# Will this change to a Trainium2 kernel pass its check?

The kernel runs 4 model parts in a row (lintf, samvit, mingru, tinystar) on the 8 cores of one Trainium2 chip. It is written with Tile and Bass and kept as a source tree under src/, which a build step joins into one file. The check builds it, runs it in the instruction-level simulator with the race detector on, and compares the outputs with a reference. The source before the change passes.

## The change

~~~diff
--- a/src/schedule.py
+++ b/src/schedule.py
@@ -83,8 +83,9 @@
             m_mlp.early(p, y1)
             part = rest.down(1)
             t_keys.turn(p, range(5, 12), (3, 4, 5, 6))
+            t_query.empty(p)
             y2, q1 = m_mlp.stage(p, trail, lambda: l_mlp.share(p, 1, side, part))
-            t_query.prepare(p, pieces.here)
+            norm.roots(p)
             q, k, hT = t_query.stage(p, y2)
             outs = [(slots.by_fours(p.gathered[name]), lambda rank, name=name: t("m." + name)) for name in ("y1", "y2")]
             mT = t_attend.stage(p, q, k, hT, lambda: exchange.to_first(p, "y1y2", outs, [y1, m_mlp.output(p)]))
--- a/src/tinystar/query.py
+++ b/src/tinystar/query.py
@@ -1,6 +1,5 @@
 from src.common.isa import ALU
 from src.common.mm import bias_col, bias_row, chain, cols_by, rows_by
-from src.common.norm import roots
 from src.common.thin import layer_norm, over_rows, tile, view
 from src.common.vectors import columns
 from src.tinystar import config as C
@@ -15,10 +14,8 @@
     pool.tensor_copy(t("t.swap")[:, 64:128], t("ident")[:, 0:64])
     p.voids = pool.memset(t("t.void"), C.VOID)
     p.prepared = pool.after(p.stream.mark("t.pick")).tensor_copy(t("t.sel"), t("t.pick"))
-def prepare(p, free):
-    pool, t = p.pool.after(free), p.t
-    roots(p)
-    p.zeros = pool.memset(t("t.qq"), 0.0)
+def empty(p):
+    p.zeros = p.pool.memset(p.t("t.qq"), 0.0)
 def norm(p, out, x, xb, order, gain, bias, ready, x_ready=None):
     t, cols = p.t, p.t("t.cols")
     room = [t("t.c")[:, 0 : x.shape[1], :], t("t.sq")[:, 0 : x.shape[1], :], t("t.cg"), t("t.root")]
~~~

## Review

The diff moves the memset of t.qq from prepare, gated on pieces.here, to empty, which is called before m_mlp.stage and carries no such gate. In src/schedule.py, where does pieces come from, and is norm imported there?

~~~text
$ cat -n src/schedule.py | sed -n '1,80p'
1	from contextlib import ExitStack
2	from src.common import consts, exchange, norm, outputs, slots, warm
3	from src.common.isa import ALU, FN
4	from src.common.program import Program
5	from src.lintf import attend as l_attend
6	from src.lintf import loads as l_loads
7	from src.lintf import mix as l_mix
8	from src.lintf import mlp as l_mlp
9	from src.lintf import plan as l_plan
10	from src.mingru import config as m_config
11	from src.mingru import loads as m_loads
12	from src.mingru import mlp as m_mlp
13	from src.mingru import plan as m_plan
14	from src.mingru import scan as m_scan
15	from src.mingru import windows as m_windows
16	from src.samvit import attend as s_attend
17	from src.samvit import loads as s_loads
18	from src.samvit import mlp as s_mlp
19	from src.samvit import plan as s_plan
20	from src.samvit import scores as s_scores
21	from src.tinystar import attend as t_attend
22	from src.tinystar import keys as t_keys
23	from src.tinystar import loads as t_loads
24	from src.tinystar import mlp as t_mlp
25	from src.tinystar import plan as t_plan
26	from src.tinystar import query as t_query
27	from src.tinystar import total as t_total
28	PLAN = [*consts.PLAN, *slots.PLAN, *l_plan.PLAN, *s_plan.PLAN, *m_plan.PLAN, *t_plan.PLAN]
29	def fill(p, core):
30	    s_small, s_weights = s_loads.batches(p, core)
31	    m_small, gates, m_wo, m_mlp_weights = m_loads.batches(p)
32	    t_small, keys, values, t_first, t_late = t_loads.batches(p, core)
33	    for small in (s_small, m_small, t_small):
34	        p.stream.park(small)
35	    for batches in (s_weights, gates, keys, m_wo, m_mlp_weights, t_first, values, t_late):
36	        p.stream.add(batches)
37	def run(tc, ins, outs):
38	    with ExitStack() as stack, tc.manual_schedule():
39	        p = Program(tc, ins, outs, PLAN, stack)
40	        t, nc = p.t, p.nc
41	        p.stream.add(l_loads.batches(p))
42	        side = nc.vector.snap(nc.vector.partition_id() // 4)
43	        p.gathered = slots.gathered(p)
44	        with p.section("stack"):
45	            p.stream.through("l.rows2")
46	            core = nc.sync.partition_id()
47	            fill(p, core)
48	            norm.roots(p)
49	            consts.make(p)
50	            nc.gpsimd.remote_dma_hostgen_rebase()
51	            k, mine = l_attend.stage(p)
52	            states = exchange.gather(p, "states", t("l.states"), t("l.mine").rearrange("p j f -> p (j f)"), mine)
53	            s_attend.empty(p)
54	            p.stream.unpark("s.vec", "s.rows")
55	            p.stream.through("l.down1", after=states.here)
56	            part, rest = l_mlp.stage(p, l_mix.stage(p, k, states), lambda: s_attend.ahead(p), lambda: s_attend.prepare(p))
57	            norm.roots(p)
58	            send = l_mlp.share(p, 0, side, part)
59	            (rows,) = exchange.swap(p, send)
60	            p.stream.through("s.up2", after=rows.here)
61	            qk, v = s_attend.stage(p, l_mlp.output(p, 0, [rows.there, send[-1]]))
62	            folds = m_windows.prepare(p)
63	            mT = s_scores.stage(p, qk, v)
64	            (heads,) = exchange.swap(p, ("heads", t("s.other"), t("s.mT").rearrange("p j r -> p (j r)"), mT))
65	            p.stream.through("t.kn1", after=heads.here)
66	            s_mlp.early(p, mT)
67	            halves, tails = s_mlp.stage(p, heads, rest)
68	            p.stream.through("m.wo", after=halves.here)
69	            ready = m_windows.ahead(p)
70	            piece = m_windows.stage(p, folds, ready, halves.there)
71	            p.act.engine.preload_act_table(FN.Silu)
72	            pieces = exchange.gather(p, "pieces", t("m.pieces"), t("m.piece").rearrange("p k r -> p (k r)"), piece)
73	            p.stream.through("m.up", after=pieces.here)
74	            y1 = m_windows.rows(p, tails.there)
75	            t_query.ahead(p)
76	            p.dve.after(p.stream.mark("t.vec")).tensor_scalar(t("t.eighth"), t("t.rows")[0:2, :], 0.125, None, ALU.mult)
77	            rest.down(0)
78	            t_keys.turn(p, range(0, 5), (4, 5, 6, 7))
79	            g = m_scan.stage(p, pieces, ready)
80	            norm.roots(p)
~~~

src/schedule.py line 2 imports norm, so norm.roots resolves, and line 72 makes pieces by exchange.gather. The name that lost its gate is t.qq, and its placement was not shown. In which lines of src/ is t.qq placed, written and read, and who uses p.zeros?

~~~text
$ grep -rnE 't\.qq|p\.zeros|"qq"|def roots|roots\(p\)|query\.prepare|\.here\b' src
src/tinystar/query.py:20:    roots(p)
src/tinystar/query.py:21:    p.zeros = pool.memset(t("t.qq"), 0.0)
src/tinystar/query.py:42:            dst, part = t("t.qq")[lo : lo + 64, :, first : first + 6], src[lo : lo + 64, :, :].rearrange("p k r -> p r k")
src/tinystar/query.py:43:            marks.append(p.act.after(s, p.zeros).copy(dst, part) if src is swapped else p.dve.after(s, p.zeros).tensor_copy(dst, part))
src/tinystar/plan.py:46:        ("t.qq", (128, 12, 32), BF16),
src/tinystar/loads.py:18:    out = np.zeros((8, 12, 96), np.float32)
src/tinystar/attend.py:14:            lane.quiet.matmul(pair[out, half, 0:384], t("t.qq")[lo : lo + 64, b, :], t("t.kT")[lo : lo + 64, b, :, :].rearrange("p i n -> p (i n)"), start=True, stop=True)
src/samvit/mlp.py:53:    roots(p)
src/schedule.py:48:            norm.roots(p)
src/schedule.py:55:            p.stream.through("l.down1", after=states.here)
src/schedule.py:57:            norm.roots(p)
src/schedule.py:60:            p.stream.through("s.up2", after=rows.here)
src/schedule.py:65:            p.stream.through("t.kn1", after=heads.here)
src/schedule.py:68:            p.stream.through("m.wo", after=halves.here)
src/schedule.py:73:            p.stream.through("m.up", after=pieces.here)
src/schedule.py:80:            norm.roots(p)
src/schedule.py:82:            p.stream.through("m.down", after=trail.here)
src/schedule.py:87:            t_query.prepare(p, pieces.here)
src/schedule.py:97:                p.foreign.append((h2s.here.sem, h2s.here.count, p.gathered[name]))
src/common/norm.py:3:def roots(p):
src/common/exchange.py:9:        self.here, self.there = here, there
src/mingru/mlp.py:28:    p.stream.through("t.wq1", after=far.here)
src/mingru/mlp.py:45:    p.stream.through("t.down", after=swapped.here)
~~~

The list puts t.qq at src/tinystar/plan.py line 46 as BF16 of (128, 12, 32), written at src/tinystar/query.py lines 21 and 43, read at src/tinystar/attend.py line 14. At which place does plan.py put t.qq, and which tensors does that place take over from?

~~~text
$ cat -n src/tinystar/plan.py | sed -n '1,70p'
1	from src.common.arena import pack
2	from src.common.isa import BF16, F32
3	FIRST, A, M, S = "l_attend", "t_attend", "t_mlp", "t_sum"
4	PLAN = [
5	    *pack("const", 4608, ("s_attend", S), [
6	        ("t.cols", (128, 40), F32),
7	        ("t.tall", (39, 128), BF16),
8	        ("t.sel", (12, 96), BF16),
9	        ("t.swap", (128, 128), BF16),
10	    ]),
11	    *pack("const", 15616, (FIRST, S), [
12	        ("t.rows", (4, 768), BF16),
13	        ("t.eighth", (2, 768), BF16),
14	        ("t.pick", (12, 96), F32),
15	        ("t.void", (1, 63), BF16),
16	    ]),
17	    *pack("w4", 0, (FIRST, A), [("t.kn", (128, 12, 6, 64), BF16)]),
18	    *pack("w4", 9216, ("m_mlp", A), [("t.vn", (128, 12, 6, 64), BF16)]),
19	    *pack("w4", 18432, ("s_mlp", A), [("t.kT", (128, 12, 3, 128), BF16)]),
20	    *pack("w1", 36864, ("m_scan", A), [
21	        ("t.wq", (128, 6, 768), BF16),
22	        ("t.wk", (128, 6, 2, 64), BF16),
23	        ("t.wv", (128, 6, 64), BF16),
24	    ]),
25	    *pack("w2", 20480, ("m_scan", S), [
26	        ("t.wo", (128, 6, 768), BF16),
27	        ("t.up", (128, 6, 384), BF16),
28	        ("t.down", (128, 3, 768), BF16),
29	    ]),
30	    *pack("act", 2048, (A, S), [
31	        ("t.c", (128, 6, 12), F32),
32	        ("t.sq", (128, 6, 12), BF16),
33	        ("t.cg", (128, 6, 12), F32),
34	        ("t.root", (128, 12), F32),
35	        ("t.hT", (128, 6, 12), BF16),
36	        ("t.xb", (128, 6, 12), BF16),
37	        ("t.qT", (128, 6, 12), BF16),
38	        ("t.vnew", (12, 64), BF16),
39	        ("t.top", (128, 3), F32),
40	        ("t.tot", (128, 3), F32),
41	        ("t.inv", (128, 3), F32),
42	        ("t.mT", (128, 6, 12), BF16),
43	        ("t.h2T", (128, 6, 12), BF16),
44	    ]),
45	    *pack("act", 4096, (A, S), [
46	        ("t.qq", (128, 12, 32), BF16),
47	        ("t.mix", (128, 3, 64), BF16),
48	        ("t.x1", (12, 768), BF16),
49	        ("t.hid", (128, 3, 96), BF16),
50	        ("t.res", (128, 6, 12), F32),
51	    ]),
52	    *pack("w2", 0, (A, S), [
53	        ("t.pr", (128, 3, 2, 384), BF16),
54	        ("t.prT", (128, 3, 6, 128), BF16),
55	    ]),
56	    *pack("w2", 9216, (M, S), [
57	        ("t.part", (96, 768), BF16),
58	        ("t.y", (96, 96), BF16),
59	    ]),
60	]
~~~

plan.py line 45 packs t.qq first in region act at 4096 for stages A to S, and 12*32 BF16 is 768 bytes per partition, so bytes 4096 to 4864 if packing starts there. Which other packs lie in region act, at which offsets and for which stages?

~~~text
$ grep -rnE 'pack\("act"|\("act"|def pack|^STAGES|"act":|m_mlp", |^[A-Z, ]+ = "[a-z_]+"' src
src/tinystar/plan.py:3:FIRST, A, M, S = "l_attend", "t_attend", "t_mlp", "t_sum"
src/tinystar/plan.py:18:    *pack("w4", 9216, ("m_mlp", A), [("t.vn", (128, 12, 6, 64), BF16)]),
src/tinystar/plan.py:30:    *pack("act", 2048, (A, S), [
src/tinystar/plan.py:45:    *pack("act", 4096, (A, S), [
src/samvit/plan.py:3:FIRST, A, M = "l_attend", "s_attend", "s_mlp"
src/samvit/plan.py:23:    *pack("act", 0, (A, M), [
src/samvit/plan.py:27:    *pack("act", 4096, (A, M), [
src/samvit/plan.py:36:    *pack("act", 11392, (A, A), [
src/samvit/plan.py:40:    *pack("act", 11392, (M, M), [
src/common/arena.py:3:STAGES = ("l_attend", "l_mlp", "s_attend", "s_mlp", "m_scan", "m_gates", "m_mlp", "t_attend", "t_mlp", "t_sum")
src/common/arena.py:11:    "act": 22528,
src/common/arena.py:18:def pack(region, start, span, items):
src/common/consts.py:4:FIRST, LAST = "l_attend", "t_sum"
src/mingru/plan.py:3:FIRST, A, G, M, T = "l_attend", "m_scan", "m_gates", "m_mlp", "t_attend"
src/mingru/plan.py:24:    *pack("act", 0, (A, T), [("m.y1", (64, 768), BF16)]),
src/mingru/plan.py:25:    *pack("act", 2048, (A, M), [
src/mingru/plan.py:32:    *pack("act", 5120, (A, M), [
src/mingru/plan.py:40:    *pack("act", 12288, (A, T), [
src/lintf/plan.py:3:A, M, SAMVIT = "l_attend", "l_mlp", "s_mlp"
src/lintf/plan.py:28:    *pack("act", 0, (A, M), [
~~~

The other act packs are in tinystar, samvit, mingru and lintf plans; those of mingru at 2048 and 5120 end at m_mlp, the stage that runs after the moved memset. Which tensors lie in these two packs, and do they reach bytes 4096 to 4864?

~~~text
$ cat -n src/mingru/plan.py | sed -n '1,60p'
1	from src.common.arena import pack
2	from src.common.isa import BF16, F32
3	FIRST, A, G, M, T = "l_attend", "m_scan", "m_gates", "m_mlp", "t_attend"
4	PLAN = [
5	    *pack("const", 1024, ("s_attend", M), [
6	        ("m.tall", (6, 128), BF16),
7	        ("m.wide", (1, 512), BF16),
8	        ("m.rows", (1, 512), BF16),
9	        ("m.cols", (128, 15), F32),
10	        ("m.fold", (128, 64), BF16),
11	        ("m.order", (64, 40), BF16),
12	    ]),
13	    *pack("w3", 0, (FIRST, M), [
14	        ("m.wy", (128, 4, 128), BF16),
15	        ("m.wu", (128, 4, 128), BF16),
16	        ("m.wf", (128, 4, 128), BF16),
17	        ("m.wo", (128, 8, 512), BF16),
18	    ]),
19	    *pack("w1", 0, ("m_scan", M), [
20	        ("m.gate", (128, 4, 768), BF16),
21	        ("m.up", (128, 4, 768), BF16),
22	    ]),
23	    *pack("w2", 14336, ("m_scan", M), [("m.down", (128, 6, 512), BF16)]),
24	    *pack("act", 0, (A, T), [("m.y1", (64, 768), BF16)]),
25	    *pack("act", 2048, (A, M), [
26	        ("m.xq", (128, 4, 40), BF16),
27	        ("m.sq", (128, 4, 40), BF16),
28	        ("m.xg", (128, 4, 40), F32),
29	        ("m.root", (128, 40), F32),
30	        ("m.piece", (128, 4, 40), BF16),
31	    ]),
32	    *pack("act", 5120, (A, M), [
33	        ("m.th", (128, 320), F32),
34	        ("m.keep", (128, 320), F32),
35	        ("m.feed", (128, 320), F32),
36	        ("m.trail", (128, 320), F32),
37	        ("m.side", (128, 320), F32),
38	        ("m.g", (128, 8, 40), BF16),
39	    ]),
40	    *pack("act", 12288, (A, T), [
41	        ("m.sg", (128, 6, 80), F32),
42	        ("m.hid", (128, 6, 80), BF16),
43	        ("m.pT", (128, 4, 40), BF16),
44	        ("m.yT", (128, 4, 40), BF16),
45	        ("m.y2", (40, 512), BF16),
46	    ]),
47	]
~~~

mingru's pack at 2048 sums 320+320+640+160+320 = 1760 bytes, ending at 3808, and the next begins at 5120, so neither reaches 4096 to 4864 by those sizes. samvit's pack at 4096 for A to M is still open, as the prior tenant. Which tensors and sizes are in it?

~~~text
$ cat -n src/samvit/plan.py | sed -n '1,60p'
1	from src.common.arena import pack
2	from src.common.isa import BF16, F32
3	FIRST, A, M = "l_attend", "s_attend", "s_mlp"
4	PLAN = [
5	    *pack("const", 7360, (FIRST, M), [
6	        ("s.wide", (4, 768), BF16),
7	        ("s.tall", (6, 128), BF16),
8	        ("s.cols", (128, 66), F32),
9	        ("s.bup", (128, 12), BF16),
10	        ("s.rows", (3, 768), BF16),
11	        ("s.half", (3, 768), BF16),
12	    ]),
13	    *pack("w2", 0, (FIRST, M), [
14	        ("s.wq", (128, 6, 384), BF16),
15	        ("s.wk", (128, 6, 384), BF16),
16	        ("s.wv", (128, 6, 384), BF16),
17	        ("s.own", (128, 3, 768), BF16),
18	        ("s.far", (128, 3, 768), BF16),
19	        ("s.up", (128, 6, 1536), BF16),
20	        ("s.down", (128, 12, 768), BF16),
21	    ]),
22	    *pack("w4", 18432, (FIRST, A), [("s.hank", (128, 6, 224), BF16)]),
23	    *pack("act", 0, (A, M), [
24	        ("s.xn", (128, 768), BF16),
25	        ("s.mT", (128, 3, 128), BF16),
26	    ]),
27	    *pack("act", 4096, (A, M), [
28	        ("s.hT", (128, 6, 128), BF16),
29	        ("s.qT", (128, 3, 128), BF16),
30	        ("s.kT", (128, 3, 128), BF16),
31	        ("s.v", (128, 6, 64), BF16),
32	        ("s.top", (128, 2, 3), F32),
33	        ("s.pr", (128, 2, 3, 128), BF16),
34	        ("s.prT", (128, 2, 3, 128), BF16),
35	    ]),
36	    *pack("act", 11392, (A, A), [
37	        ("s.shifted", (128, 2, 3, 128), F32),
38	        ("s.inverse", (128, 3, 128), F32),
39	    ]),
40	    *pack("act", 11392, (M, M), [
41	        ("s.xh", (128, 768), F32),
42	        ("s.h2T", (128, 6, 128), BF16),
43	        ("s.hid", (128, 12, 128), BF16),
44	        ("s.part", (128, 768), BF16),
45	    ]),
46	]
~~~

samvit puts s.hT, 6*128 BF16 or 1536 bytes, at 4096 to 5632, so t.qq overwrites its first 768 bytes. The old gate pieces.here is gone from this memset. In src/tinystar/query.py, what does ahead put on p.pool before the memset, and what do the later uses of p.zeros wait for?

~~~text
$ cat -n src/tinystar/query.py | sed -n '1,60p'
1	from src.common.isa import ALU
2	from src.common.mm import bias_col, bias_row, chain, cols_by, rows_by
3	from src.common.norm import roots
4	from src.common.thin import layer_norm, over_rows, tile, view
5	from src.common.vectors import columns
6	from src.tinystar import config as C
7	from src.tinystar.residual import early
8	B = C.SEQS
9	def ahead(p):
10	    t, pool = p.t, p.pool
11	    m = columns(p, t("t.cols"), [(t("t.tall"), [tile(0)])], 3, p.stream.mark("t.vec"), p.act)
12	    bias = t("t.cols")[:, C.BIAS_Q : C.BIAS_Q + 6]
13	    p.bias_q = pool.after(m).tensor_scalar(bias, bias, C.SCALE, None, ALU.mult)
14	    pool.tensor_copy(t("t.swap")[:, 0:64], t("ident")[:, 64:128])
15	    pool.tensor_copy(t("t.swap")[:, 64:128], t("ident")[:, 0:64])
16	    p.voids = pool.memset(t("t.void"), C.VOID)
17	    p.prepared = pool.after(p.stream.mark("t.pick")).tensor_copy(t("t.sel"), t("t.pick"))
18	def prepare(p, free):
19	    pool, t = p.pool.after(free), p.t
20	    roots(p)
21	    p.zeros = pool.memset(t("t.qq"), 0.0)
22	def norm(p, out, x, xb, order, gain, bias, ready, x_ready=None):
23	    t, cols = p.t, p.t("t.cols")
24	    room = [t("t.c")[:, 0 : x.shape[1], :], t("t.sq")[:, 0 : x.shape[1], :], t("t.cg"), t("t.root")]
25	    return layer_norm(p, out, x, xb, order, cols[:, gain : gain + 6], cols[:, bias : bias + 6], room, C.EPS, p.bank[0], ready, x_ready)
26	def stage(p, y2):
27	    t, cols = p.t, p.t("t.cols")
28	    x = t("m.yT")[:, :, 0:B]
29	    hT = norm(p, t("t.hT"), x, x, C.ORDER, C.GAIN_A, C.BIAS_A, y2)
30	    p.res = early(p, y2)
31	    p.doubled = p.dve.after(p.stream.mark("t.wk")).tensor_copy(t("t.wk")[:, :, 1, :], t("t.wk")[:, :, 0, :])
32	    q, qb = None, p.bank[1]
33	    for j in range(6):
34	        q = chain(p, qb.ap[:, j * B : j * B + B], cols_by(t("t.hT"), t("t.wq"), tile(j)), [hT, p.stream.mark("t.wq0", "t.wq1"), qb.free])
35	    q = p.dve.after(q, p.bias_q).scalar_tensor_tensor(t("t.qT"), view(qb, 6, B), C.SCALE, over_rows(cols[:, C.BIAS_Q : C.BIAS_Q + 6], B), ALU.mult, ALU.add)
36	    qb.free = q
37	    s = chain(p, p.bank[0].ap[:, 0 : 6 * B], [(t("t.swap"), t("t.qT").rearrange("p k r -> p (k r)"))], [q, p.prepared, p.bank[0].free])
38	    swapped = view(p.bank[0], 6, B)
39	    marks = []
40	    for lo, even, odd in ((0, t("t.qT"), swapped), (64, swapped, t("t.qT"))):
41	        for first, src in ((0, even), (6, odd)):
42	            dst, part = t("t.qq")[lo : lo + 64, :, first : first + 6], src[lo : lo + 64, :, :].rearrange("p k r -> p r k")
43	            marks.append(p.act.after(s, p.zeros).copy(dst, part) if src is swapped else p.dve.after(s, p.zeros).tensor_copy(dst, part))
44	    p.bank[0].free = marks
45	    return marks, new_key(p, hT), hT
46	def new_key(p, hT):
47	    t, kb = p.t, p.bank[2]
48	    wk = t("t.wk").rearrange("p k a e -> p k (a e)")
49	    k = chain(p, kb.ap[:, 0:B], cols_by(t("t.hT"), wk, tile(0)) + [bias_col(p, t("t.rows"), C.ROW_K, tile(0), B)], [hT, p.doubled, kb.free])
50	    kb.free = p.act.after(k).copy(t("t.kT")[64:128, :, 2, 64], kb.ap[64:128, 0:B])
51	    return kb.free
52	def new_rows(p, hT):
53	    t, vb = p.t, p.bank[0]
54	    steps = rows_by(t("t.hT"), t("t.wv"), slice(0, 64)) + [bias_row(p, t("t.rows"), C.ROW_V, slice(0, 64), B)]
55	    v = chain(p, vb.ap[:B, 0:64], steps, [hT, vb.free, p.stream.mark("t.wv")])
56	    vb.free = p.act.after(v).copy(t("t.vnew"), vb.ap[:B, 0:64])
57	    return vb.free
58	def new_values(p, v):
59	    t, marks = p.t, []
60	    for bank, seqs in ((0, range(0, 8)), (1, range(8, B))):
~~~

query.py line 13 makes pool wait for m from columns, passed p.act, before the moved memset; prepare's wait on pieces.here goes. Open: s.hT readers against m, other pool work that leaned on pieces.here, lintf tiles used by rest. In src/common/exchange.py, named by the earlier list, what does here mean, and which engine issues and waits?

~~~text
$ cat -n src/common/exchange.py | sed -n '1,75p'
1	from concourse.libnrt import CoreAddress, get_dma_mask_from_physical, logical_to_physical_core_id
2	from concourse.replica_groups import get_cc_xor_peer_info
3	from src.common.isa import GROUP
4	from src.common.lanes import Mark
5	CORES_PER_NODE = 128
6	TO_FIRST = 4 * 16 + 4 * 8
7	class Sent:
8	    def __init__(self, here, there):
9	        self.here, self.there = here, there
10	def _semaphores(p, name):
11	    return [p.tc.alloc_semaphore(f"{name}_{end}", fresh=True) for end in ("in", "out")]
12	def _track(p, arrived, n, dst, sent, m, src):
13	    p.foreign += [(arrived, n, dst), (sent, m, src)]
14	    return Sent(Mark(sent, m), Mark(arrived, n))
15	def flat(marks):
16	    if isinstance(marks, (list, tuple)):
17	        return [m for part in marks for m in flat(part)]
18	    return [] if marks is None else [marks]
19	def _broadcast(p, name, dst, src, ready, **how):
20	    arrived, sent = _semaphores(p, name)
21	    pool, last = p.nc.gpsimd, flat(ready)
22	    p.pool.after(last[:-1])
23	    if not p.entered:
24	        how["bir_kernel_barrier"], p.entered = GROUP, True
25	    trigger = pool.remote_dma_broadcast_einops(dst, src, remote_sem=arrived, local_sem=sent, **how)
26	    if last:
27	        trigger.wait_op(last[-1].sem, last[-1].count, "sem-ge")
28	    return _track(p, arrived, trigger.ins.remote_sem_inc(), dst, sent, pool.remote_dma_broadcast_local_sem_inc, src)
29	def gather(p, name, every, mine, ready):
30	    return _broadcast(p, name, every, mine, ready, repeat="R p f -> S p R f")
31	def scatter(p, name, out, mine, ready, pattern="R p S f -> S p R f", **sizes):
32	    return _broadcast(p, name, out, mine, ready, rearrange=pattern, sizes=sizes or None)
33	def swap(p, *sends):
34	    ends = [_semaphores(p, name) for name, *_ in sends]
35	    pool = p.nc.gpsimd
36	    for arm in pool.switch_core_id(n=CORES_PER_NODE):
37	        peer = get_cc_xor_peer_info(arm.logical, 4)
38	        for (arrived, sent), (_, theirs, mine, ready) in zip(ends, sends):
39	            for m in flat(ready):
40	                pool.wait_ge(m.sem, m.count)
41	            pool.remote_dma(theirs, mine, remote_sem=arrived, local_sem=sent, pid=peer.peer_pid, routing_id=peer.peer_routing_id, dma_engine_mask=peer.peer_dma_mask)
42	    n = bin(peer.peer_dma_mask).count("1")
43	    return [_track(p, arrived, n, theirs, sent, n, mine) for (arrived, sent), (_, theirs, mine, _) in zip(ends, sends)]
44	def share(p, name, slots, mine, ready):
45	    ends = [_semaphores(p, f"{name}{k}") for k in range(2)]
46	    pool, sent = p.nc.gpsimd, ends[0][1]
47	    for arm in pool.switch_core_id(n=CORES_PER_NODE):
48	        peer, self_ = get_cc_xor_peer_info(arm.logical, 4), CoreAddress.from_physical(logical_to_physical_core_id(arm.logical))
49	        slot = 1 - arm.logical % 8 // 4
50	        for m in flat(ready):
51	            pool.wait_ge(m.sem, m.count)
52	        for pid, rid, mask in ((peer.peer_pid, peer.peer_routing_id, peer.peer_dma_mask), (self_.pnc, self_.rid, 0xFFFF & ~peer.peer_dma_mask)):
53	            pool.remote_dma(slots[slot], mine, remote_sem=ends[slot][0], local_sem=sent, pid=pid, routing_id=rid, dma_engine_mask=mask)
54	    n = bin(peer.peer_dma_mask).count("1")
55	    p.foreign += [(ends[k][0], n, slots[k]) for k in range(2)] + [(sent, 16, mine)]
56	    return [Mark(end[0], n) for end in ends], Mark(sent, 16)
57	def to_first(p, name, pieces, ready):
58	    arrived, sent = _semaphores(p, name)
59	    pool = p.nc.gpsimd
60	    for arm in pool.switch_core_id(n=CORES_PER_NODE):
61	        rank = arm.logical % 8
62	        here, there = (logical_to_physical_core_id(k) for k in (arm.logical, arm.logical - rank))
63	        first, mask = CoreAddress.from_physical(there), get_dma_mask_from_physical(here, there)
64	        for m in flat(ready):
65	            pool.wait_ge(m.sem, m.count)
66	        for gathered, mine in pieces:
67	            pool.remote_dma(gathered[rank], mine(rank), remote_sem=arrived, local_sem=sent, pid=first.pnc, routing_id=first.rid, dma_engine_mask=mask)
68	        own = len(pieces) * bin(mask).count("1")
69	        if rank:
70	            pool.nop().then_inc(arrived, len(pieces) * TO_FIRST)
71	        if own < len(pieces) * 16:
72	            pool.nop().then_inc(sent, len(pieces) * 16 - own)
73	    for gathered, mine in pieces:
74	        p.foreign += [(arrived, len(pieces) * TO_FIRST, gathered), (sent, len(pieces) * 16, mine(0))]
~~~

exchange.py lines 12 to 14 make here the mark of the sent semaphore, so pieces.here said that m.piece had been read out; pool issues the sends. t.qq does not touch m.piece's bytes by the sizes. Following s.hT and the lintf pack in act: which lines read or write s.hT, which lintf tiles lie in act, and where is columns defined?

~~~text
$ grep -rnE '"s\.hT"|^ +.*\("l\.[a-z0-9A-Z]+", \(|pack\("act"|def columns|def down|def early|def chain|pool\.after\(p' src
src/tinystar/query.py:17:    p.prepared = pool.after(p.stream.mark("t.pick")).tensor_copy(t("t.sel"), t("t.pick"))
src/tinystar/plan.py:30:    *pack("act", 2048, (A, S), [
src/tinystar/plan.py:45:    *pack("act", 4096, (A, S), [
src/tinystar/residual.py:9:def early(p, y2):
src/samvit/mlp.py:13:def early(p, mT):
src/samvit/plan.py:23:    *pack("act", 0, (A, M), [
src/samvit/plan.py:27:    *pack("act", 4096, (A, M), [
src/samvit/plan.py:28:        ("s.hT", (128, 6, 128), BF16),
src/samvit/plan.py:36:    *pack("act", 11392, (A, A), [
src/samvit/plan.py:40:    *pack("act", 11392, (M, M), [
src/samvit/attend.py:36:            m = scaled(p, lane, t("s.hT")[:, i, :], bf16(p.bank[bank])[:, n * 128 : n * 128 + 128],
src/samvit/attend.py:48:        q = chain(p, qb.ap[:, 0:128], cols_by(t("s.hT"), t("s.wq"), s), [hT, p.stream.mark("s.wq"), qb.free])
src/samvit/attend.py:50:        k = chain(p, kb.ap[:, 0:128], cols_by(t("s.hT"), t("s.wk"), s), [p.stream.mark("s.wk"), kb.free])
src/samvit/attend.py:53:    v = chain(p, vb.ap[:, 0:384], rows_by(t("s.hT"), t("s.wv"), slice(0, 384)) + [bias_row(p, t("s.rows"), C.ROW_V, slice(0, 384), 128)], [p.stream.mark("s.wv", "s.rows"), vb.free])
src/common/mm.py:1:def chain(p, out, steps, ready=None, part=None):
src/common/slots.py:4:    ("l.states", (128, 8, 260), BF16),
src/common/slots.py:5:    ("l.h2s", (128, 2, 512), BF16),
src/common/slots.py:6:    ("l.qfar", (128, 2, 512), BF16),
src/common/vectors.py:30:def columns(p, cols, parts, bank, ready, lane):
src/mingru/windows.py:9:    p.pool.after(p.empty).tensor_tensor(t("m.fold"), ident[:, 0:64], ident[:, 64:128], ALU.add)
src/mingru/mlp.py:13:def early(p, y1):
src/mingru/plan.py:24:    *pack("act", 0, (A, T), [("m.y1", (64, 768), BF16)]),
src/mingru/plan.py:25:    *pack("act", 2048, (A, M), [
src/mingru/plan.py:32:    *pack("act", 5120, (A, M), [
src/mingru/plan.py:40:    *pack("act", 12288, (A, T), [
src/lintf/mlp.py:51:    def down(self, half):
src/lintf/plan.py:8:        ("l.bup", (128, 8), BF16),
src/lintf/plan.py:9:        ("l.rows", (5, 512), BF16),
src/lintf/plan.py:11:    *pack("const", 4480, (A, SAMVIT), [("l.cols", (128, 24), F32)]),
src/lintf/plan.py:13:        ("l.wk", (128, 4, 512), BF16),
src/lintf/plan.py:14:        ("l.wv", (128, 4, 512), BF16),
src/lintf/plan.py:15:        ("l.wq", (128, 4, 512), BF16),
src/lintf/plan.py:16:        ("l.wo", (128, 4, 512), BF16),
src/lintf/plan.py:18:    *pack("w1", 14336, (M, SAMVIT), [("l.rest", (128, 8, 128), BF16)]),
src/lintf/plan.py:20:        ("l.up", (128, 4, 1024), BF16),
src/lintf/plan.py:21:        ("l.down", (128, 8, 512), BF16),
src/lintf/plan.py:24:        ("l.q", (128, 2, 512), BF16),
src/lintf/plan.py:25:        ("l.y", (128, 2, 512), BF16),
src/lintf/plan.py:27:    *pack("w4", 9216, (A, SAMVIT), [("l.x1z", (128, 2, 512), F32)]),
src/lintf/plan.py:28:    *pack("act", 0, (A, M), [
(55 lines in all)
~~~

s.hT is written at src/samvit/attend.py line 36 and read by chains at lines 48, 50 and 53; line 28 of lintf's plan ends at l_mlp, its tile names beyond line 28 not shown. columns is at src/common/vectors.py line 30. Does the mark m, awaited by pool before the memset, follow a matmul, and on which engine?

~~~text
$ cat -n src/common/vectors.py | sed -n '1,60p'
1	from src.common.isa import BF16
2	def every(step, k, start=0):
3	    return slice(start + k, start + 128 * step, step)
4	FOUR = [every(4, k) for k in range(4)]
5	SIX = [every(6, k) for k in range(6)]
6	JOINED = FOUR + [every(2, k, 512) for k in range(2)]
7	REPEATED = FOUR + [every(2, k) for k in range(2)]
8	def hidden(tiles):
9	    return [every(tiles, k) for k in range(tiles)]
10	def tiled(src, joined=False):
11	    if joined:
12	        return [src[0:512, :].rearrange("(p k) n -> p k n", k=4), src[512:768, :].rearrange("(p k) n -> p k n", k=2)]
13	    return src.rearrange("(p k) n -> p k n", p=128)
14	def pieces(tile, src, first, last, step=1):
15	    return [(tile[:, k : k + step, :], src[:, k : k + step, :]) for k in range(first, last, step)]
16	def plain(src):
17	    return src.rearrange("(k p) n -> p k n", p=128)
18	def wide_loads(vectors, stack):
19	    return [(stack[i : i + 1, : v.shape[0]], v.rearrange("(a n) -> a n", a=1)) for i, v in enumerate(vectors)]
20	def column_load(vector, columns):
21	    return columns, vector.rearrange("(p k) -> p k", p=128)
22	def tall_loads(vectors, stack):
23	    loads, at = [], 0
24	    for v in vectors:
25	        n = v.shape[0] // 128
26	        loads.append((stack[at : at + n, :], v.rearrange("(a n) -> a n", n=128)))
27	        at += n
28	    assert at == stack.shape[0]
29	    return loads
30	def columns(p, cols, parts, bank, ready, lane):
31	    dst = p.bank[bank].ap.bitcast(BF16)
32	    at, todo = 0, [(stack, s) for stack, slices in parts for s in slices]
33	    for i, (stack, s) in enumerate(todo):
34	        rows = stack.shape[0]
35	        step = rows + rows % 2
36	        lane_ = p.pe.after(ready, p.ident_ready, p.bank[bank].free)
37	        m = (lane_ if i == len(todo) - 1 else lane_.quiet).transpose(dst[:, at : at + rows], stack[:, s], p.t("ident")[:rows, :rows])
38	        at += step
39	    src = dst[:, 0:at]
40	    out = lane.after(m).copy(cols[:, 0:at], src) if lane is p.act else lane.after(m).tensor_copy(cols[:, 0:at], src)
41	    p.bank[bank].free = out
42	    return out
~~~

vectors.py lines 37 and 40 answer: m follows a transpose on p.pe and then a copy on p.act. Still open is m.piece, 3488 to 3808 by sizes, under tinystar's pack at 2048, since pool no longer waits for pieces.here. Does m_mlp.stage in src/mingru/mlp.py make y2 depend on m.up, whose load follows pieces.here?

~~~text
$ cat -n src/mingru/mlp.py | sed -n '1,62p'
1	from src.common import exchange
2	from src.common.isa import ALU, FN
3	from src.common.mm import bias_col, chain
4	from src.common.thin import onto_tiles, rms_norm, rows_again, tile, turned_product, view
5	from src.common.turn import bf16
6	from src.common.warm import spin
7	from src.mingru import config as C
8	RESIDUAL = 7
9	RING = ((1, 2), (3, 4))
10	HALF = 3
11	def rows_of(p, who):
12	    return view(p.bank[RESIDUAL], 4, C.BOTH)[:, :, who * C.ROWS : (who + 1) * C.ROWS]
13	def early(p, y1):
14	    t, bank = p.t, p.bank[RESIDUAL]
15	    steps = [(k, *step) for k in range(4) for step in ((t("m.y1")[:, tile(k)], t("m.order")), bias_col(p, t("m.rows"), 0, tile(k), C.ROWS))]
16	    return onto_tiles(p, rows_of(p, 0), steps, [y1, bank.free])
17	def stage(p, trail, other):
18	    t, rows, bank = p.t, C.ROWS, p.bank[RESIDUAL]
19	    x1, h2T = rows_of(p, 0), t("m.h2")[:, 0, :]
20	    steps = [(r, t("m.gT")[:, r, :]) for r in range(8)]
21	    m = turned_product(p, bank, t("m.wo"), steps, rows, 4, [trail.there, p.stream.mark("m.wo")], onto=True, pitch=C.BOTH)
22	    sq = p.act.after(m).activation(t("m.sq"), x1, FN.Square)
23	    spin(p, 5, 2)
24	    gain = t("m.cols")[:, C.GAIN_M : C.GAIN_M + 4]
25	    h2 = rms_norm(p, h2T.rearrange("p (k r) -> p k r", k=4), x1, t("m.sq"), gain, (t("m.xg"), t("m.root")), C.EPS, p.bank[0], sq)
26	    p.act.engine.preload_act_table(FN.Silu)
27	    (far,) = exchange.swap(p, ("m_h2", t("m.h2")[:, 1, :], h2T, h2))
28	    p.stream.through("t.wq1", after=far.here)
29	    send = other()
30	    spin(p, 5, 3)
31	    hid, both = [], t("m.h2").rearrange("p s (k r) -> p s k r", k=4)
32	    for c, (gb, ub) in enumerate(RING):
33	        for b, w in ((gb, t("m.gate")), (ub, t("m.up"))):
34	            for n in range(HALF):
35	                cols = slice(n * C.BOTH, (n + 1) * C.BOTH)
36	                m = chain(p, p.bank[b].ap[:, cols], [(w[:, k, tile(HALF * c + n)], both[:, :, k, :]) for k in range(4)], [h2, far.there, p.stream.mark("m.gate", "m.up"), p.bank[b].free])
37	            if b == gb:
38	                g = p.act.after(m).activation(t("m.sg")[:, HALF * c : HALF * c + HALF, :], view(p.bank[gb], HALF, C.BOTH), FN.Silu)
39	        hid.append(p.dve.after(m, g).tensor_tensor(t("m.hid")[:, HALF * c : HALF * c + HALF, :], view(p.bank[ub], HALF, C.BOTH), t("m.sg")[:, HALF * c : HALF * c + HALF, :], ALU.mult))
40	        p.bank[gb].free, p.bank[ub].free = g, hid[-1]
41	    steps = [(j, t("m.hid")[:, j, :], hid[j // HALF], p.stream.mark("m.down")) for j in range(2 * HALF)]
42	    m = turned_product(p, bank, t("m.down"), steps, C.BOTH, 4, onto=True)
43	    share = p.dve.after(m).tensor_copy(t("m.pT"), rows_of(p, 1))
44	    swapped, later = exchange.swap(p, ("m_p", t("m.far"), t("m.pT").rearrange("p k r -> p (k r)"), share), send)
45	    p.stream.through("t.down", after=swapped.here)
46	    other = t("m.far").rearrange("p (k r) -> p k r", k=4)
47	    parts = [p.dve.after(swapped.there, share).tensor_tensor(t("m.yT")[:, :, s], x1[:, :, s], other[:, :, s], ALU.add) for s in (slice(0, C.CRIT), slice(C.CRIT, rows))]
48	    bank.free = parts[1]
49	    return parts[0], [later.there, send[-1]]
50	def output(p):
51	    t, bank = p.t, p.bank[1]
52	    m = rows_again(p, bank, t("m.yT"), p.bank[RESIDUAL].free)
53	    bank.free = p.act.after(m).copy(t("m.y2"), bf16(bank, C.ROWS)[:, 0:512])
54	    return bank.free
~~~

mlp.py lines 36 to 47 answer: y2 follows matmuls waiting for m.up, so m.piece's send precedes it through the load, likely. New: line 29 runs other, the l_mlp.share of schedule line 86, after the moved memset. In src/lintf, which tiles do share and down use, and do they lie in act under t.qq?

~~~text
$ grep -rnE 'side|half|part|rest|pack\(|^        \("l\.[^wqyub]|def ' src/lintf
src/lintf/mix.py:10:def queries(p, k):
src/lintf/mix.py:17:def residual(p):
src/lintf/mix.py:22:    return chain(p, p.bank[RESIDUAL].ap, [(t("ident"), t("l.x")), bias], [p.bank[RESIDUAL].free, p.stream.mark("l.rows2")], part="first")
src/lintf/mix.py:23:def summed(p, states):
src/lintf/mix.py:29:def ratio(p, q, state):
src/lintf/mix.py:50:def stage(p, k, states):
src/lintf/mix.py:58:    return chain(p, p.bank[RESIDUAL].ap, rows_by(p.t("l.mT"), p.t("l.wo"), ALL), [mT, p.stream.mark("l.wo")], part="next")
src/lintf/config.py:8:def column(cols, norm, tile, row):
src/lintf/mlp.py:13:def norm(p, x1, gap):
src/lintf/mlp.py:32:def rows_of(p, slot):
src/lintf/mlp.py:34:def product(p, there):
src/lintf/mlp.py:35:    t, part = p.t, p.bank[PARTS[0]]
src/lintf/mlp.py:39:    return chain(p, part.ap, steps, part.free)
src/lintf/mlp.py:41:    def __init__(self, p, there):
src/lintf/mlp.py:43:    def up(self, half, bank):
src/lintf/mlp.py:45:        tiles = range(4 * half, 4 * half + 4)
src/lintf/mlp.py:48:    def gelu(self):
src/lintf/mlp.py:50:            self.hid += gelu(self.p, self.p.t("l.rest"), self.p.bank[bank], tiles, self.p.t("l.cols"), C.BIAS_UP, m)
src/lintf/mlp.py:51:    def down(self, half):
src/lintf/mlp.py:52:        p, part = self.p, self.p.bank[PARTS[1]]
src/lintf/mlp.py:53:        steps = [(p.t("l.rest")[:, j, :], p.t("l.down")[:, j, :], self.hid[j], p.stream.mark(f"l.down{half}")) for j in range(4 * half, 4 * half + 4)]
src/lintf/mlp.py:54:        return chain(p, part.ap, steps, None if half else part.free, part="next" if half else "first")
src/lintf/mlp.py:55:def stage(p, x1, gap, behind):
src/lintf/mlp.py:61:    m = chain(p, bank.ap, [bias_row(p, t("l.rows"), C.ROW_DOWN, ALL, 128)], bank.free, part="next")
src/lintf/mlp.py:67:def share(p, slot, side, part):
src/lintf/mlp.py:69:    own = 1 - side if slot == 0 else side
src/lintf/mlp.py:71:    bank.free = p.dve.after(part, p.residual, p.empty).tensor_tensor(t("l.q")[:, slot, :], bank.ap, residual, ALU.add)
src/lintf/mlp.py:73:def output(p, slot, ready):
src/lintf/plan.py:5:    *pack("const", 1024, (A, M), [
src/lintf/plan.py:9:        ("l.rows", (5, 512), BF16),
src/lintf/plan.py:11:    *pack("const", 4480, (A, SAMVIT), [("l.cols", (128, 24), F32)]),
src/lintf/plan.py:12:    *pack("w1", 0, (A, A), [
src/lintf/plan.py:18:    *pack("w1", 14336, (M, SAMVIT), [("l.rest", (128, 8, 128), BF16)]),
src/lintf/plan.py:19:    *pack("w1", 16384, (A, SAMVIT), [
src/lintf/plan.py:21:        ("l.down", (128, 8, 512), BF16),
src/lintf/plan.py:23:    *pack("w1", 32768, (M, SAMVIT), [
src/lintf/plan.py:27:    *pack("w4", 9216, (A, SAMVIT), [("l.x1z", (128, 2, 512), F32)]),
src/lintf/plan.py:28:    *pack("act", 0, (A, M), [
src/lintf/plan.py:29:        ("l.x", (128, 512), BF16),
src/lintf/plan.py:30:        ("l.xn", (128, 512), BF16),
(57 lines in all)
~~~

src/lintf/plan.py and mlp.py answer: share writes l.q, down reads l.rest and l.down, and lines 18 to 24 pack these in w1, not in act; the act pack ends at l_mlp. Still open are the arena's alignment rule, p.t for an early touch and which engines write tinystar's tiles over m.piece. Does the changed kernel pass on 8 cores?

## Verdict

1. The change zeroes t.qq on pool before m_mlp.stage, without the pieces.here wait; roots keeps its place, through the norm import at schedule.py line 2.
2. Weightiest hazard: t.qq starts at act 4096 and takes 12*32*2 = 768 bytes, inside s.hT (4096 to 5632). samvit/attend.py lines 48, 50 and 53 read s.hT by chains. t_query.ahead, later at schedule.py line 75, runs columns: a transpose on p.pe, then a copy on p.act, and query.py line 13 makes pool wait for that copy. The chains likely run on PE too, in order, so pool's memset follows them and the s.hT writes they awaited. Closed, given PE order.
3. Live mingru tiles: the pack at 2048 ends at 2048+1760 = 3808, the next starts at 5120, m.y1 ends at 1536 and the last pack starts at 12288. No overlap by these sizes; the arena's alignment was not read.
4. l_mlp.share, now after the memset, writes l.q, and down uses l.rest and l.down, in w1. Closed.
5. m.piece lies below t.qq. Later users of its bytes likely follow y2, which follows m.up, loaded after pieces.here (schedule.py line 73). The writers were not read, so weighed as open but likely safe.
6. The copies that write t.qq still wait for p.zeros at query.py line 43; the memset adds no wait, so it cannot block pool. p.t's handling of an early touch was not read. The kernel likely passes.

Forecast: passes.

## The check

~~~text
tile_stack_lintf_samvit_mingru_tinystar.py: 46 modules, 1735 lines
Relative error of output 0 in the simulator: 3.418e-03
Relative error of output 1 in the simulator: 4.462e-03
Relative error of output 2 in the simulator: 5.449e-03
Relative error of output 3 in the simulator: 6.430e-03
1 passed
~~~

## What the pass rests on

The changed kernel passed, with errors up to 6.430e-03, so the open points did not fire. The pool wait for m at query.py line 13 is one guard, but exchange.py lines 40 and 27 also make pool wait before sends. In src/samvit/attend.py, which engines write and read s.hT, and does pool work stand among them?

~~~text
$ cat -n src/samvit/attend.py | sed -n '1,60p'
1	from src.common.isa import ALU, FN
2	from src.common.mm import bias_row, chain, cols_by, rows_by
3	from src.common.norm import centred, roots, statistics
4	from src.common.turn import bf16, scaled, turn
5	from src.common.vectors import JOINED, REPEATED, SIX, columns
6	from src.common.warm import spin
7	from src.samvit import config as C
8	EVEN, ODD = 5, 6
9	Q_BANKS, K_BANKS = (2, 3, 7), (0, 1, 2)
10	def empty(p):
11	    m = p.pool.memset(p.t("l.x1z")[:, 1, :], 0.0)
12	    m = p.pool.after(m).memset(p.t("s.hank")[32:64, :, :], 0.0)
13	    p.empty = p.pool.after(m).memset(p.t("s.hank")[64:128, :, :], 0.0)
14	def ahead(p):
15	    parts = [(p.t("s.wide"), JOINED), (p.t("s.wide"), SIX), (p.t("s.tall"), [slice(0, 128)])]
16	    columns(p, p.t("s.cols")[:, 0 : C.BIAS_UP], parts, 1, p.stream.mark("s.vec"), p.act)
17	    p.act.copy(p.t("s.cols")[:, C.BIAS_UP : C.BIAS_UP + 12], p.t("s.bup"))
18	def prepare(p):
19	    t = p.t
20	    p.dve.after(p.stream.mark("s.rows")).tensor_scalar(t("s.half")[:2, :], t("s.rows")[:2, :], 0.5, None, ALU.mult)
21	def position_bias(p, par, ready):
22	    t, bank = p.t, p.bank[(EVEN, ODD)[par]]
23	    steps = [(t("flip")[:, c : c + 128], t("s.hank")[:, par::2, c : c + 128]) for c in range(0, 128, 32)]
24	    chain(p, bank.ap[:, 0:384], steps, [ready, bank.free, p.empty, p.stream.mark("s.hank")], part="first")
25	def norm(p, rows):
26	    t, cols = p.t, p.t("s.cols")
27	    x = t("l.y")[:, 0:1, :]
28	    root = statistics(p, x, [(slice(None), c) for c in C.CHUNKS], t("stat"), t("mean"), t("root")[:, 0:1], C.EPS, rows)
29	    xn = centred(p, t("s.xn")[:, 0:512].rearrange("p (a f) -> p a f", a=1), x, t("mean"), t("root")[:, 0:1], root)
30	    position_bias(p, 1, rows)
31	    spin(p, 2, 1, after=p.steps[0])
32	    turned = turn(p, t("s.xn")[:, 0:512], (1, 0), (REPEATED[4:6], REPEATED[0:4]), xn)[::-1]
33	    marks = []
34	    for lane, bank, tiles in ((p.dve, 0, range(0, 4)), (p.act, 1, range(4, 6))):
35	        for n, i in enumerate(tiles):
36	            m = scaled(p, lane, t("s.hT")[:, i, :], bf16(p.bank[bank])[:, n * 128 : n * 128 + 128],
37	                       C.column(cols, C.TILES_A, i, C.GAIN_A), C.column(cols, C.TILES_A, i, C.BIAS_A), turned[bank])
38	        p.bank[bank].free = m
39	        marks.append(m)
40	    position_bias(p, 0, turned)
41	    return marks
42	def project(p, hT):
43	    t, cols = p.t, p.t("s.cols")
44	    vb = p.bank[4]
45	    for j in range(3):
46	        s = slice(j * 128, j * 128 + 128)
47	        qb, kb = p.bank[Q_BANKS[j]], p.bank[K_BANKS[j]]
48	        q = chain(p, qb.ap[:, 0:128], cols_by(t("s.hT"), t("s.wq"), s), [hT, p.stream.mark("s.wq"), qb.free])
49	        q = p.dve.after(q).tensor_scalar(t("s.qT")[:, j, :], qb.ap[:, 0:128], cols[:, C.BIAS_Q + j : C.BIAS_Q + j + 1], C.SCALE, ALU.add, ALU.mult)
50	        k = chain(p, kb.ap[:, 0:128], cols_by(t("s.hT"), t("s.wk"), s), [p.stream.mark("s.wk"), kb.free])
51	        k = p.act.after(k).activation(t("s.kT")[:, j, :], kb.ap[:, 0:128], FN.Identity, bias=cols[:, C.BIAS_K + j : C.BIAS_K + j + 1])
52	        qb.free, kb.free = q, k
53	    v = chain(p, vb.ap[:, 0:384], rows_by(t("s.hT"), t("s.wv"), slice(0, 384)) + [bias_row(p, t("s.rows"), C.ROW_V, slice(0, 384), 128)], [p.stream.mark("s.wv", "s.rows"), vb.free])
54	    v = p.dve.after(v).tensor_copy(t("s.v"), vb.ap[:, 0:384].rearrange("p (h f) -> p h f", h=6))
55	    vb.free = v
56	    return [q, k], v
57	def stage(p, rows):
58	    return project(p, norm(p, rows))
~~~

The same pass leaves open how an engine waits: the order of the memset on pool rests on how lanes carry waits from one instruction to the next. Which lines of src/common/lanes.py, named by the import in exchange.py line 4, define after and quiet, and do they drop a wait that was already made?

~~~text
$ grep -rnE . src/common/lanes.py
1:EPOCH = [0]
2:class Mark:
3:    def __init__(self, sem, count):
4:        self.sem, self.count, self.epoch = sem, count, EPOCH[0]
5:class Quiet:
6:    def __init__(self, lane):
7:        self.lane = lane
8:    def __getattr__(self, op):
9:        return lambda *args, **how: self.lane.issue(op, False, args, how)
10:class Lane:
11:    def __init__(self, name, engine, sem):
12:        self.name, self.engine, self.sem = name, engine, sem
13:        self.quiet = Quiet(self)
14:        self.begin()
15:    def begin(self):
16:        self.count, self.covered, self.seen, self.touched = 0, True, {}, {}
17:    def after(self, *marks):
18:        for m in marks:
19:            if isinstance(m, (list, tuple)):
20:                self.after(*m)
21:            elif m is not None and m.epoch == EPOCH[0] and self.seen.get(id(m.sem), 0) < m.count:
22:                self.engine.wait_ge(m.sem, m.count)
23:                self.seen[id(m.sem)] = m.count
24:        return self
25:    def issue(self, op, marked, args, how):
26:        for a in (*args, *how.values()):
27:            tensor = getattr(a, "tensor", None)
28:            if tensor is not None and tensor.name not in self.touched:
29:                self.touched[tensor.name] = a
30:        inst = getattr(self.engine, op)(*args, **how)
31:        self.covered = marked
32:        if not marked:
33:            return None
34:        inst.then_inc(self.sem, 1)
35:        self.count += 1
36:        return Mark(self.sem, self.count)
37:    def __getattr__(self, op):
38:        return lambda *args, **how: self.issue(op, True, args, how)
~~~

attend.py lines 34 to 36 write s.hT on p.dve and p.act; no pool work shows there. lanes.py lines 17 to 23 wait ahead on the engine, so each earlier pool wait also holds the memset. Following swap at schedule.py line 64 and gather at line 72, where in src/ does p.pool or gpsimd work or wait?

~~~text
$ grep -rnE '\.pool\b|pool = |gpsimd|pool\.' src
src/tinystar/query.py:9:    t, pool = p.t, p.pool
src/tinystar/query.py:12:    p.bias_q = pool.after(m).tensor_scalar(bias, bias, C.SCALE, None, ALU.mult)
src/tinystar/query.py:13:    pool.tensor_copy(t("t.swap")[:, 0:64], t("ident")[:, 64:128])
src/tinystar/query.py:14:    pool.tensor_copy(t("t.swap")[:, 64:128], t("ident")[:, 0:64])
src/tinystar/query.py:15:    p.voids = pool.memset(t("t.void"), C.VOID)
src/tinystar/query.py:16:    p.prepared = pool.after(p.stream.mark("t.pick")).tensor_copy(t("t.sel"), t("t.pick"))
src/tinystar/query.py:18:    p.zeros = p.pool.memset(p.t("t.qq"), 0.0)
src/tinystar/residual.py:12:    p.pool.after(y2).tensor_tensor(t("t.res")[:, 0:4, :], t("m.yT")[:, :, 0:B], over_rows(bias[:, 0:4], B), ALU.add)
src/tinystar/residual.py:13:    return p.pool.tensor_tensor(t("t.res")[:, 4:6, :], t("m.yT")[:, 0:2, 0:B], over_rows(bias[:, 4:6], B), ALU.add)
src/samvit/attend.py:11:    m = p.pool.memset(p.t("l.x1z")[:, 1, :], 0.0)
src/samvit/attend.py:12:    m = p.pool.after(m).memset(p.t("s.hank")[32:64, :, :], 0.0)
src/samvit/attend.py:13:    p.empty = p.pool.after(m).memset(p.t("s.hank")[64:128, :, :], 0.0)
src/schedule.py:50:            nc.gpsimd.remote_dma_hostgen_rebase()
src/common/consts.py:15:    pool, ident, flip = p.pool, p.t("ident"), p.t("flip")
src/common/consts.py:16:    a = pool.memset(ident, 0.0)
src/common/consts.py:17:    p.ident_ready = pool.after(a).affine_select(ident, ident, [[-1, 128]], ALU.not_equal, 1.0, base=0, channel_multiplier=1)
src/common/consts.py:19:        p.eps_ready = pool.memset(p.t("eps")[:, i : i + 1], value)
src/common/consts.py:20:    pool.memset(p.t("ones"), 1.0)
src/common/consts.py:21:    a = pool.memset(flip, 0.0)
src/common/consts.py:22:    pool.after(a).affine_select(flip, flip, [[1, 224]], ALU.not_equal, 1.0, base=-127, channel_multiplier=1)
src/common/exchange.py:21:    pool, last = p.nc.gpsimd, flat(ready)
src/common/exchange.py:22:    p.pool.after(last[:-1])
src/common/exchange.py:25:    trigger = pool.remote_dma_broadcast_einops(dst, src, remote_sem=arrived, local_sem=sent, **how)
src/common/exchange.py:28:    return _track(p, arrived, trigger.ins.remote_sem_inc(), dst, sent, pool.remote_dma_broadcast_local_sem_inc, src)
src/common/exchange.py:35:    pool = p.nc.gpsimd
src/common/exchange.py:36:    for arm in pool.switch_core_id(n=CORES_PER_NODE):
src/common/exchange.py:40:                pool.wait_ge(m.sem, m.count)
src/common/exchange.py:41:            pool.remote_dma(theirs, mine, remote_sem=arrived, local_sem=sent, pid=peer.peer_pid, routing_id=peer.peer_routing_id, dma_engine_mask=peer.peer_dma_mask)
src/common/exchange.py:46:    pool, sent = p.nc.gpsimd, ends[0][1]
src/common/exchange.py:47:    for arm in pool.switch_core_id(n=CORES_PER_NODE):
src/common/exchange.py:51:            pool.wait_ge(m.sem, m.count)
src/common/exchange.py:53:            pool.remote_dma(slots[slot], mine, remote_sem=ends[slot][0], local_sem=sent, pid=pid, routing_id=rid, dma_engine_mask=mask)
src/common/exchange.py:59:    pool = p.nc.gpsimd
src/common/exchange.py:60:    for arm in pool.switch_core_id(n=CORES_PER_NODE):
src/common/exchange.py:65:            pool.wait_ge(m.sem, m.count)
src/common/exchange.py:67:            pool.remote_dma(gathered[rank], mine(rank), remote_sem=arrived, local_sem=sent, pid=first.pnc, routing_id=first.rid, dma_engine_mask=mask)
src/common/exchange.py:70:            pool.nop().then_inc(arrived, len(pieces) * TO_FIRST)
src/common/exchange.py:72:            pool.nop().then_inc(sent, len(pieces) * 16 - own)
src/common/program.py:14:        engines = dict(pe=nc.tensor, act=nc.scalar, dve=nc.vector, pool=nc.gpsimd)
src/common/program.py:16:        self.pe, self.act, self.dve, self.pool = (self.lanes[k] for k in engines)
(45 lines in all)
~~~

The list shows no pool work in src/samvit beyond attend.py lines 11 to 13, and the swap at schedule.py line 64 puts a wait for mT on pool before the changed memset. What does the check say when the memset stands ahead of that wait, next to the use of s.hT?

The change rests most on where pool meets the memset of t.qq: behind the wait for mT in the swap of heads (schedule.py line 64), the send of m.piece and the wait for m at query.py line 12. By then the chains on s.hT are over. Called right after s_attend.stage, the memset follows on pool the send of rows, which waits for nothing of s_attend.stage, so its writes to bytes 4096 to 4864 meet the unordered dve writes and the reads of s.hT.

~~~diff
--- a/src/schedule.py
+++ b/src/schedule.py
@@ -59,6 +59,7 @@
             (rows,) = exchange.swap(p, send)
             p.stream.through("s.up2", after=rows.here)
             qk, v = s_attend.stage(p, l_mlp.output(p, 0, [rows.there, send[-1]]))
+            t_query.empty(p)
             folds = m_windows.prepare(p)
             mT = s_scores.stage(p, qk, v)
             (heads,) = exchange.swap(p, ("heads", t("s.other"), t("s.mT").rearrange("p j r -> p (j r)"), mT))
@@ -83,7 +84,6 @@
             m_mlp.early(p, y1)
             part = rest.down(1)
             t_keys.turn(p, range(5, 12), (3, 4, 5, 6))
-            t_query.empty(p)
             y2, q1 = m_mlp.stage(p, trail, lambda: l_mlp.share(p, 1, side, part))
             norm.roots(p)
             q, k, hT = t_query.stage(p, y2)
~~~

Data race: the race detector should stop the run with RaceCondition between pool's memset of t.qq and an access to s.hT, likely one of its writes on dve.

~~~text
tile_stack_lintf_samvit_mingru_tinystar.py: 46 modules, 1735 lines
E   concourse.bass_interp.WorkerRaceCondition: Worker process crashed during simulation: 1 (exit code 1), 2 (exit code 1), 4 (exit code 1), 5 (exit code 1), 6 (exit code 1), 8 (exit code 1)
E   Worker 1 raised bass_rust.RaceCondition: Single-core race (core 0)
E   WRITE(timed_kernel/s.hT_1642) without proper synchronization with prior op WRITE(timed_kernel/t.qq_1723) which is Pool instruction #18, but this WRITE is only synchronized with Pool instructions through #17.
E   Prior Instruction I-1724 :  PL Memset out=[dt.bfloat16@timed_kernel/t.qq_1723_set:[[384, 128], [1, 384]]] mode=Const constant=0  update:S[lane_pool]++1 layer=timed_kernel
E   Current Instruction I-1644 : DVE TensorScalarPtr wait:S[lane_pe]>=43 out=[dt.bfloat16@timed_kernel/s.hT_1642_set:[[768, 128], [1, 128]]] in=[dt.bfloat16@pair0_set:[[2048, 128], [1, 128]], dt.float32@timed_kernel/s.cols_413_set:[[66, 128], [1, 1]], dt.float32@timed_kernel/s.cols_413_set+1:[[66, 128], [1, 1]]] op0=AluOpType.mult reverse0=False op1=AluOpType.add reverse1=False apply_transpose=False is_tensor_scalar_addr=False is_scalar_tensor_tensor=False is_tensor_tensor_scan=False negate_second_output=False  update:S[lane_dve]++1 layer=timed_kernel
E   Prior WRITE AP: PhysicalAccessPattern(ap=[[384, 128], [1, 384]], offset=0, dtype=dt.bfloat16, dynamic_ap_info=None, memref='timed_kernel/t.qq_1723', memsetref='timed_kernel/t.qq_1723_set', shape_register=None, bass_ap=None)
E   Current WRITE AP: PhysicalAccessPattern(ap=[[768, 128], [1, 128]], offset=0, dtype=dt.bfloat16, dynamic_ap_info=None, memref='timed_kernel/s.hT_1642', memsetref='timed_kernel/s.hT_1642_set', shape_register=None, bass_ap=None)
E   Shadow view of prior WRITE:365
E   Shadow view of current WRITE:417
E   Prior Instruction Traceback:
E     File "test_sim_stack_lintf_samvit_mingru_tinystar.py", line 1161, in test_tile_stack_lintf_samvit_mingru_tinystar
E       _rtest()
E     File "test_sim_stack_lintf_samvit_mingru_tinystar.py", line 867, in test_tile_stack_lintf_samvit_mingru_tinystar
E       _ret = tile_stack_lintf_samvit_mingru_tinystar_kernel(tc, ins, outs)
E     File "src/main.py:18, in tile_stack_lintf_samvit_mingru_tinystar_kernel
E       schedule__run(tc, ins, outs)
E     File "src/schedule.py:62, in schedule__run
E       tinystar_query__empty(p)
E     File "src/tinystar/query.py:18, in tinystar_query__empty
E       p.zeros = p.pool.memset(p.t("t.qq"), 0.0)
E     File "src/common/lanes.py:38, in <lambda>
E       return lambda *args, **how: self.issue(op, True, args, how)
E     File "src/common/lanes.py:30, in issue
E       inst = getattr(self.engine, op)(*args, **how)
E   Current Instruction Traceback:
E     File "test_sim_stack_lintf_samvit_mingru_tinystar.py", line 1161, in test_tile_stack_lintf_samvit_mingru_tinystar
E       _rtest()
E     File "test_sim_stack_lintf_samvit_mingru_tinystar.py", line 867, in test_tile_stack_lintf_samvit_mingru_tinystar
E       _ret = tile_stack_lintf_samvit_mingru_tinystar_kernel(tc, ins, outs)
E     File "src/main.py:18, in tile_stack_lintf_samvit_mingru_tinystar_kernel
E       schedule__run(tc, ins, outs)
E     File "src/schedule.py:61, in schedule__run
E       qk, v = samvit_attend__stage(p, lintf_mlp__output(p, 0, [rows.there, send[-1]]))
E     File "src/samvit/attend.py:58, in samvit_attend__stage
E       return samvit_attend__project(p, samvit_attend__norm(p, rows))
E     File "src/samvit/attend.py:36, in samvit_attend__norm
E       m = common_turn__scaled(p, lane, t("s.hT")[:, i, :], common_turn__bf16(p.bank[bank])[:, n * 128 : n * 128 + 128],
E     File "src/common/turn.py:19, in common_turn__scaled
E       return lane.after(mark).tensor_scalar(out, src, gain, bias, common_isa__ALU.mult, common_isa__ALU.add)
E     File "src/common/lanes.py:38, in <lambda>
...
E     File "src/common/lanes.py:30, in issue
E       inst = getattr(self.engine, op)(*args, **how)
E   caused by RuntimeError: in instruction I-1644: OpDebugInfo(OpDebugInfoData { op_name: None, tensorizer_id: None, filename: Some("tile_stack_lintf_samvit_mingru_tinystar.py"), lineno: Some(94), bass_funcname: Some("common_lanes__Lane.issue"), kernel_name: Some("test_tile_stack_lintf_samvit_mingru_tinystar:timed_kernel"), 
E   (The other workers' errors are in this exception's `raised`, and on stderr.)
1 failed
~~~

## Why

In src/tinystar/plan.py and src/samvit/plan.py, t.qq and s.hT both start at 4096 in act, so the memset needs an order against s.hT's accesses. In the changed src/schedule.py it stands on pool behind the heads swap's wait for mT, the pieces gather, and t_query.ahead, where pool waits for an act copy that follows a PE transpose. These likely order it after s.hT's last reads without pieces.here. Called right after s_attend.stage, the memset (Pool instruction #18) raced with a DVE write of s.hT, which was synchronized with Pool only through #17. That move passed several waits at once, so the runs do not isolate which one suffices.

In these runs the t.qq memset failed right after s_attend.stage and held behind those later pool waits, with or without the wait on pieces.here.

Read before the verdict: src/schedule.py:1-80, src/tinystar/plan.py:1-70, src/mingru/plan.py:1-60, src/samvit/plan.py:1-60, src/tinystar/query.py:1-60, src/common/exchange.py:1-75, src/common/vectors.py:1-60, src/mingru/mlp.py:1-62.
